# Will this change to a Trainium2 kernel pass its check?

The kernel runs 3 model parts in a row (beit, qwen317, starcoder3) on the 8 cores of one Trainium2 chip. It is written with Tile and Bass and kept as a source tree under src/, which a build step joins into one file. The check builds it, runs it in the instruction-level simulator with the race detector on, and compares the outputs with a reference. The source before the change passes.

## The change

~~~diff
--- a/src/order/qwen.py
+++ b/src/order/qwen.py
@@ -19,9 +19,7 @@
     at = q_qkv.turn(k, at, 0)
     at = b_mlp.down(k, at, 0, 2, turned0, 2, (1,))
     at = q_attn.score(k, at, 0, n)
-    n = at.n
     at = q_qkv.product(k, at, 1, 9)
-    stream.issue(k, star.loads(k, 0, (s.pn, n + 1)), 2)
     n = at.n
     at = q_attn.turn(k, at, 0, u)
     turned1 = at.n
@@ -57,8 +55,10 @@
     return at, done, at.w - 1
 def mlp(k, at, attention_done, beit_down):
     nc, s = k.nc, k.s
-    stream.issue(k, star.loads(k, 1, attention_done), 3)
-    stream.issue(k, star.loads(k, 2, (s.pw, 2 * at.w)), 3)
+    stream.issue(k, qwen.loads(k, 4, ((s.got[13], 16),)), 5)
+    stream.issue(k, star.loads(k, 0, attention_done), 5)
+    stream.issue(k, star.loads(k, 1, None), 5)
+    stream.issue(k, star.loads(k, 2, (s.pw, 2 * at.w)), 5)
     step, turned = [at], []
     def turn(m, made):
         def stage():
@@ -81,9 +81,9 @@
     w = at.w
     for h in range(2):
         q_mlp.block(k, w, w, 1, 0, h, 14)
-    stream.issue(k, star.loads(k, 3, (s.pw, 2 * w + 2)), 4)
-    stream.issue(k, star.loads(k, 4, None), 4)
-    stream.issue(k, star.loads(k, 5, (s.pw, 2 * w + 4)), 4)
+    stream.issue(k, star.loads(k, 3, (s.pw, 2 * w + 2)), 6)
+    stream.issue(k, star.loads(k, 4, (s.sent[17], 16)), 6)
+    stream.issue(k, star.loads(k, 5, None), 6)
     norm.table(k)
     n = at.n
     step[0] = s_tok.arrive_sum(k, q_tok.leave(k, at, 0, 15), 0, n)
--- a/src/order/start.py
+++ b/src/order/start.py
@@ -23,6 +23,6 @@
     stream.issue(k, qwen.loads(k, 0))
     stream.issue(k, beit.mlp_loads(k))
     stream.issue(k, qwen.loads(k, 1), 4)
-    stream.issue(k, qwen.loads(k, 2), 2)
-    stream.issue(k, qwen.loads(k, 3, ((s.cp, 12), None)), 2)
+    stream.issue(k, qwen.loads(k, 2, ((s.got[30], 16),)), 5)
+    stream.issue(k, qwen.loads(k, 3, ((s.got[9], 16), (s.sent[10], 16), (s.cp, 12))), 6)
 
--- a/src/qwen317/plan.py
+++ b/src/qwen317/plan.py
@@ -37,11 +37,12 @@
         yield "qwgate0", half(0, "gate", 0), gates[1]
     elif part == 2:
         yield "qwgate1", half(0, "gate", 1), gates[0]
+    elif part == 3:
         for h in range(2):
             yield f"qwup{h}", half(1, "up", h), gates[h]
+        yield "qdown0", by_rows(t.qdown_w, ins["qwen317_w_down"], 0), gates[2]
     else:
-        for i in range(2):
-            yield f"qdown{i}", by_rows(t.qdown_w, ins["qwen317_w_down"], i), gates[i]
+        yield "qdown1", by_rows(t.qdown_w, ins["qwen317_w_down"], 1), gates[0]
 def small(k, eng):
     ins, t, sem = k.ins, k.t, k.s.vec2
     for i, n in enumerate(("cos", "sin")):
~~~

## Review

The change moves some weight loads, gates several on other semaphores and alters the trailing number of stream.issue. This first look asks what src/order/qwen.py does around the moved stream.issue lines, and which stages stand before and after them.

~~~text
$ cat -n src/order/qwen.py | sed -n '1,80p'
1	from src.beit import mlp as b_mlp
2	from src.beit.config import REST
3	from src.common import exchange, norm, stream
4	from src.common.warm import warm
5	from src.qwen317 import attention as q_attn, mlp as q_mlp, plan as qwen, qkv as q_qkv, tokens as q_tok
6	from src.starcoder3 import plan as star, tokens as s_tok
7	def attention(k, at, turned0, turned4):
8	    nc, s = k.nc, k.s
9	    u = at.soft
10	    at = q_qkv.product(k, at, 0, 8)
11	    at = q_qkv.rotate(k, at, 0)
12	    at = b_mlp.down(k, at, 0, 2, turned0, 2, (0,))
13	    b_mlp.table(k)
14	    one = at.n
15	    at = b_mlp.up(k, at, 1, 4)
16	    b_mlp.activate(k, 3, one, turned4)
17	    norm.table(k)
18	    n = at.n
19	    at = q_qkv.turn(k, at, 0)
20	    at = b_mlp.down(k, at, 0, 2, turned0, 2, (1,))
21	    at = q_attn.score(k, at, 0, n)
22	    n = at.n
23	    at = q_qkv.product(k, at, 1, 9)
24	    stream.issue(k, star.loads(k, 0, (s.pn, n + 1)), 2)
25	    n = at.n
26	    at = q_attn.turn(k, at, 0, u)
27	    turned1 = at.n
28	    at = b_mlp.turn(k, at, 3, one)
29	    at = q_attn.mix(k, at, 0, n)
30	    n = at.n - 1
31	    at = q_qkv.rotate(k, at, 1)
32	    for eng in (nc.scalar, nc.vector):
33	        for x in (5, 6):
34	            eng.wait_ge(s.sent[x], 16)
35	    at = q_attn.project(k, at, 0, n, 10)
36	    at = b_mlp.down(k, at, 1, 3, turned1, 2, (0,))
37	    n = at.n
38	    at = q_qkv.turn(k, at, 1)
39	    at = b_mlp.down(k, at, 1, 3, turned1, 2, (1,))
40	    at = q_attn.score(k, at, 1, n)
41	    b_mlp.table(k)
42	    two = at.n
43	    at = b_mlp.up(k, at, 2, 31)
44	    b_mlp.activate(k, 4, two, turned0)
45	    norm.table(k)
46	    at = q_tok.enter_sum(k, at, 0, 10)
47	    n = at.n
48	    at = q_attn.turn(k, at, 1, u + 2)
49	    turned2 = at.n
50	    at = b_mlp.turn(k, at, 4, two)
51	    at = q_tok.enter_finish(k, at, 0, 13)
52	    at = q_attn.mix(k, at, 1, n)
53	    n = at.n - 1
54	    at = q_attn.project(k, at, 1, n, 11)
55	    done = (s.pw, 2 * at.w)
56	    at = b_mlp.down(k, at, 2, 4, turned2, 30)
57	    return at, done, at.w - 1
58	def mlp(k, at, attention_done, beit_down):
59	    nc, s = k.nc, k.s
60	    stream.issue(k, star.loads(k, 1, attention_done), 3)
61	    stream.issue(k, star.loads(k, 2, (s.pw, 2 * at.w)), 3)
62	    step, turned = [at], []
63	    def turn(m, made):
64	        def stage():
65	            turned.append(step[0].n)
66	            step[0] = q_mlp.turn(k, step[0], m, made, 0)
67	        return stage
68	    w = at.w
69	    for i in range(2):
70	        for h in range(2):
71	            q_mlp.block(k, w + i, w, 0, i, h, 13, turn(0, w + 1) if i and h else None)
72	            if (i, h) == (0, 0):
73	                step[0] = q_tok.enter_sum(k, step[0], 1, 11)
74	            if (i, h) == (0, 1):
75	                norm.table(k)
76	                step[0] = q_tok.enter_finish(k, step[0], 1, 14)
77	    at = q_mlp.down(k, step[0]._replace(w=w + 2), 0, w + 1, turned[0], 10)
78	    q_attn.send(k, 15, 0, (at.w - 2, at.w - 1))
79	    nc.gpsimd.wait_ge(s.got[15], 16)
80	    b_mlp.send(k, 12, REST, [beit_down])
~~~

The lines show star load 0 at line 24 with a wait on s.pn, and the attention stages around it; line 22's n feeds the removed issue alone, since line 25 sets it again. Next question: what does the rest of the mlp function issue and in which order?

~~~text
$ cat -n src/order/qwen.py | sed -n '78,140p'
78	    q_attn.send(k, 15, 0, (at.w - 2, at.w - 1))
79	    nc.gpsimd.wait_ge(s.got[15], 16)
80	    b_mlp.send(k, 12, REST, [beit_down])
81	    w = at.w
82	    for h in range(2):
83	        q_mlp.block(k, w, w, 1, 0, h, 14)
84	    stream.issue(k, star.loads(k, 3, (s.pw, 2 * w + 2)), 4)
85	    stream.issue(k, star.loads(k, 4, None), 4)
86	    stream.issue(k, star.loads(k, 5, (s.pw, 2 * w + 4)), 4)
87	    norm.table(k)
88	    n = at.n
89	    step[0] = s_tok.arrive_sum(k, q_tok.leave(k, at, 0, 15), 0, n)
90	    def center():
91	        step[0] = s_tok.arrive_center(k, step[0], 0)
92	    q_mlp.block(k, w + 1, w, 1, 1, 0, 14, center)
93	    step[0] = s_tok.arrive_finish(k, step[0], 0, 17)
94	    q_mlp.block(k, w + 1, w, 1, 1, 1, 14, turn(1, w + 1))
95	    at = q_mlp.down(k, step[0]._replace(w=w + 2), 1, w + 1, turned[1], 11)
96	    nc.gpsimd.wait_ge(s.sent[12], 16)
97	    q_attn.send(k, 16, 1, (at.w - 2, at.w - 1))
98	    nc.gpsimd.wait_ge(s.pw, 2 * at.w)
99	    exchange.grant(k, 1)
100	    return at
~~~

The moved loads go through stream.issue with a trailing number; some issues in src/order/start.py give none. Question: what does src/common/stream.py do with that number, the gate and the tile?

~~~text
$ grep -rnE . src/common/stream.py
1:from src.common.sems import LOADS
2:def issue(k, loads, depth=LOADS):
3:    nc, ring = k.nc, k.s.ld
4:    for name, dmas, gate in loads:
5:        if gate is not None:
6:            nc.sync.wait_ge(*gate)
7:        for dst, src in dmas:
8:            i = k.dmas
9:            if i >= depth:
10:                nc.sync.wait_ge(ring[(i - depth) % LOADS], 16 * ((i - depth) // LOADS + 1))
11:            nc.sync.dma_start(dst, src).then_inc(ring[i % LOADS], 16)
12:            k.dmas = i + 1
13:        k.load[name] = (k.dmas - min(len(dmas), LOADS), k.dmas)
14:def landed(k, eng, *names):
15:    for name in names:
16:        for i in range(*k.load[name]):
17:            eng.wait_ge(k.s.ld[i % LOADS], 16 * (i // LOADS + 1))
18:def by_features(dst, w, h):
19:    rows = w.rearrange("(h p j) n -> h j p n", p=128, j=8)
20:    return [(dst[:, j, :], rows[h, j]) for j in range(8)]
21:def by_rows(dst, w, block, to=None):
22:    part = lambda b: slice(1024 * b, 1024 * b + 1024)
23:    rows = w.rearrange("(c p) n -> c p n", p=128)
24:    return [(dst[:, c, part(block if to is None else to)], rows[c, :, part(block)]) for c in range(rows.shape[0])]
~~~

The change rearranges the parts in src/qwen317/plan.py. Question: what do loads, gates, half and by_rows give there before the change?

~~~text
$ cat -n src/qwen317/plan.py | sed -n '1,80p'
1	from src.common import arena
2	from src.common.arena import stack
3	from src.common.stream import by_features, by_rows
4	from src.common.types import BF, F32
5	VECTORS = ("qwen317_g_a", "qwen317_g_m", "starcoder3_g_m", "starcoder3_b_m")
6	STARTS = (0, 16, 32, 56, 80)
7	A = arena.ACTS
8	ROWS = [
9	    *stack(4_160, 0, 9, ("qvec", [128, 80], BF), ("qvecf", [128, 80], F32), ("qms", [128, 2, 3], F32), ("qy", [128, 32, 16], BF)),
10	    *stack(arena.QWEN_W, 0, 3, ("qqkv_w", [128, 16, 512], BF), ("qo_w", [128, 2, 2048], BF)),
11	    *stack(arena.QWEN_W + 24_576, 0, 5, ("qgu_w", [128, 2, 16, 768], BF)),
12	    *stack(arena.QWEN_W + 73_728, 1, 5, ("qdown_w", [128, 6, 2048], BF)),
13	    *stack(arena.BEIT_W, 3, 3, ("qn", [128, 3, 128], F32), ("qsw", [128, 3, 128], F32), ("qv", [128, 3, 128], F32),
14	           ("qkt", [128, 3, 256], BF), ("qp", [128, 4, 256], BF)),
15	    *stack(A, 3, 3, ("qrot", [128, 2, 384], BF), ("qval", [128, 2, 128], BF), ("qpts", [128, 2, 512], BF), ("qmix", [128, 2, 256], BF)),
16	    *stack(arena.QWEN_W + 93_184, 0, 0, ("qgs", [128, 2, 2, 128], F32)),
17	    *stack(A + 62_720, 0, 3, ("qcg", [128, 2, 3, 128], F32), ("qsg", [128, 2, 3, 128], F32), ("qcs", [128, 2, 2, 64], BF), ("qg", [128, 2, 128], BF)),
18	    *stack(A + 62_720, 5, 9, ("qrows", [33, 3072], BF)),
19	    *stack(6_144, 2, 3, ("qz", [128, 256, 8], BF)),
20	    *stack(A + 42_752, 4, 5, ("qhall", [128, 256, 16], BF)),
21	    *stack(A + 50_944, 2, 5, ("qhs", [128, 32, 16], BF), ("qzs", [128, 32, 8], BF)),
22	    *stack(A + 52_480, 2, 6, ("qx", [128, 32, 16], F32)),
23	    *stack(A + 16_384, 3, 6, ("qgot", [128, 2, 2048], BF)),
24	    *stack(A + 30_720, 3, 6, ("qpart0", [128, 2048], BF)),
25	    *stack(A + 6_144, 3, 6, ("qpart1", [128, 2048], BF)),
26	    *stack(arena.BEIT_W, 5, 5, ("qact", [128, 2, 768], F32), ("qhr", [128, 2, 768], BF), ("qhidt", [128, 2, 768], BF)),
27	]
28	def loads(k, part, gates=(None, None)):
29	    ins, t = k.ins, k.t
30	    half = lambda i, n, h: by_features(t.qgu_w[:, i, 8 * h:8 * h + 8, :], ins[f"qwen317_w_{n}"], h)
31	    if part == 0:
32	        for n, a, b in (("q", 0, 256), ("k", 256, 384), ("v", 384, 512)):
33	            w = ins[f"qwen317_w_{n}"].rearrange("(h p j) n -> h p j n", p=128, j=8)
34	            yield f"qw{n}", [(t.qqkv_w[:, 8 * h:8 * h + 8, a:b], w[h]) for h in range(2)], gates[0]
35	    elif part == 1:
36	        yield "qo_w", by_rows(t.qo_w, ins["qwen317_w_o"], 0) + by_rows(t.qo_w, ins["qwen317_w_o"], 1), gates[0]
37	        yield "qwgate0", half(0, "gate", 0), gates[1]
38	    elif part == 2:
39	        yield "qwgate1", half(0, "gate", 1), gates[0]
40	        for h in range(2):
41	            yield f"qwup{h}", half(1, "up", h), gates[h]
42	    else:
43	        for i in range(2):
44	            yield f"qdown{i}", by_rows(t.qdown_w, ins["qwen317_w_down"], i), gates[i]
45	def small(k, eng):
46	    ins, t, sem = k.ins, k.t, k.s.vec2
47	    for i, n in enumerate(("cos", "sin")):
48	        eng.dma_start(t.qcs[:, i], ins[f"qwen317_{n}"].rearrange("(m t) d -> t m d", t=128)).then_inc(sem, 16)
49	    for i, n in enumerate(("g_qn", "g_kn")):
50	        eng.dma_start(t.qg[:, i], ins[f"qwen317_{n}"][:].unsqueeze(0).to_broadcast([128, 128])).then_inc(sem, 16)
51	def vec(k, name):
52	    i = VECTORS.index(name)
53	    return k.t.qvecf[:, STARTS[i]:STARTS[i + 1]]
54	def part(k, m):
55	    return (k.t.qpart0, k.t.qpart1)[m]
~~~

Star loads 0, 1, 4 and 5 get other gates, None for 1 and 5; loads 2 and 3 keep theirs. Question: what does each part of src/starcoder3/plan.py yield?

~~~text
$ grep -rnE . src/starcoder3/plan.py
1:from src.common import arena
2:from src.common.arena import stack
3:from src.common.stream import by_features, by_rows
4:from src.common.types import BF, F32
5:A, Q = arena.ACTS, arena.QWEN_W
6:ROWS = [
7:    *stack(14_848, 0, 9, ("srow", [1, 768], BF)),
8:    *stack(17_664, 0, 9, ("pick", [33, 32], BF)),
9:    *stack(Q, 4, 7, ("sup0_w", [128, 16, 768], BF)),
10:    *stack(arena.BEIT_W + 12_288, 5, 7, ("sup1_w", [128, 8, 768], BF)),
11:    *stack(Q + 24_576, 6, 7, *((f"sdown{i}_w", [128, 6, 1024], BF) for i in range(3))),
12:    *stack(A + 10_240, 5, 6, ("shall0", [128, 128, 24], BF)),
13:    *stack(A + 24_576, 5, 7, ("shall1", [128, 128, 24], BF)),
14:    *stack(A + 37_376, 5, 7, ("sx", [128, 32, 24], F32), ("shs", [128, 32, 24], BF)),
15:    *stack(Q + 86_016, 6, 7, ("shr", [128, 2, 768], BF)),
16:    *stack(A, 7, 7, ("spart", [128, 2, 3072], BF)),
17:    *stack(Q + 61_440, 6, 7, ("shidt", [128, 2, 768], BF)),
18:    *stack(A + 42_752, 7, 7, ("srows", [16, 6, 1024], BF)),
19:    *stack(Q + 73_728, 7, 7, ("sgot", [128, 2, 3072], BF)),
20:    *stack(arena.BEIT_W, 7, 7, *((f"sout{i}", [128, 1024 * n], BF) for i, n in enumerate((1, 2, 1, 1, 1)))),
21:]
22:PIECES = ((0, 1, 27), (1, 3, 28), (3, 4, 29), (4, 5, 32), (5, 6, 33))
23:UNDER_OUT = ("qact", "qhr", "qhidt", "qn", "qsw", "qv", "qkt", "qp", "bqkv_w", "bo_w", "bup_w", "bdown_w", "sup1_w")
24:def loads(k, part, gate):
25:    up, t = k.ins["starcoder3_w_up"], k.t
26:    if part < 2:
27:        chunks = [d for h in range(2) for d in by_features(t.sup0_w[:, 8 * h:8 * h + 8, :], up, h)]
28:        yield f"sup{part}", (chunks[:10], chunks[10:])[part], gate
29:    elif part == 2:
30:        yield "sup2", by_features(t.sup1_w, up, 2), gate
31:        yield "sbias", [(t.qrows[32:33, :], k.ins["starcoder3_b_down"][:].unsqueeze(0))], None
32:    else:
33:        i = part - 3
34:        yield f"sdown{i}", by_rows(getattr(t, f"sdown{i}_w"), k.ins["starcoder3_w_down"], i, 0), gate
35:def up_weight(k, j, cols):
36:    return k.t.sup0_w[:, j, cols] if j < 16 else k.t.sup1_w[:, j - 16, cols]
~~~

stream.issue makes the sync engine wait on each gate, then on the ring count for the given depth; None gives no gate wait. Changed part 3 puts qwup0, qwup1 and qdown0 behind three gates. Question: what offsets and eras does src/common/arena.py set?

~~~text
$ grep -rnE . src/common/arena.py
1:from types import SimpleNamespace
2:from src.common.types import BF, F32
3:SBUF = 212_640
4:FIXED, BEIT_W, ACTS, QWEN_W = 0, 18_432, 43_008, 113_664
5:def stack(offset, born, dies, *items):
6:    rows = []
7:    for name, shape, dtype in items:
8:        size = 4 if dtype is F32 else 2
9:        for d in shape[1:]:
10:            size *= d
11:        rows.append((name, shape, dtype, offset, -(-size // 32) * 32, born, dies))
12:        offset += -(-size // 32) * 32
13:    return rows
14:def check(rows):
15:    for i, (name, _, _, at, size, born, dies) in enumerate(rows):
16:        assert at + size <= SBUF, (name, at + size)
17:        for other, _, _, at2, size2, born2, dies2 in rows[:i]:
18:            assert name != other and (at + size <= at2 or at2 + size2 <= at or dies < born2 or dies2 < born), (name, other)
19:def place(nc, base, rows):
20:    check(rows)
21:    return SimpleNamespace(**{name: nc.alloc_sbuf_tensor_at(name, shape, dtype, offset=base + at) for name, shape, dtype, at, *_ in rows})
22:def wide(k, w):
23:    return k.psum[:, w % 2 * 1024:w % 2 * 1024 + 1024]
24:def narrow(k, n):
25:    b = 4 + n % 4
26:    return k.psum[:, b * 512:b * 512 + 512]
27:def narrow16(k, n):
28:    return narrow(k, n).bitcast(BF)
~~~

Candidate hazards: gates on got[30], got[9], sent[10], got[13], sent[17] and s.cp met by other increments; changed gates of star loads 0, 1, 4 and 5; sync order that blocks. Question: what does src/common/exchange.py do with got and sent?

~~~text
$ grep -rnE . src/common/exchange.py
1:def scatter(k, x, out, in_):
2:    return k.nc.gpsimd.remote_dma_broadcast_einops(
3:        out, in_, remote_sem=k.s.got[x], local_sem=k.s.sent[x], rearrange="R (S p) m f -> S (R p) m f", sizes={"p": 16})
4:def gather(k, x, out, in_):
5:    return k.nc.gpsimd.remote_dma_broadcast_einops(
6:        out, in_, remote_sem=k.s.got[x], local_sem=k.s.sent[x], repeat="R p m f -> S p m R f")
7:def grant(k, c):
8:    return k.nc.gpsimd.remote_sem_update_broadcast(remote_sem=k.s.credit[c], local_sem=k.s.credit_sent[c])
~~~

The tile users in the qwen multilayer part decide when qdown1 must be there. Question: what does src/qwen317/mlp.py do in block, turn and down?

~~~text
$ grep -rnE . src/qwen317/mlp.py
1:from src.common import project
2:from src.common.arena import wide
3:from src.common.matmul import accumulate, accumulate_begin
4:from src.common.stream import landed
5:from src.common.types import AF, OP
6:from src.qwen317.plan import part
7:def block(k, w, w_gate, m, i, h, x, between=None):
8:    nc, s, t = k.nc, k.s, k.t
9:    a, b = (0, 512, 768)[h:h + 2]
10:    bank, cols = wide(k, w)[:, a:b], slice(a, b)
11:    if h == 0:
12:        nc.tensor.wait_ge(s.got[x], 16)
13:        landed(k, nc.tensor, *(("qwgate0", "qwgate1"), ("qwup0", "qwup1"))[i])
14:        nc.tensor.wait_ge(s.fw[w % 2], 2 * (w // 2))
15:    left, right = lambda j: t.qhall[:, m * 128:m * 128 + 128, j], lambda j: t.qgu_w[:, i, j, cols]
16:    if between is not None:
17:        accumulate_begin(k, bank, left, right, 8)
18:        between()
19:    accumulate(k, bank, left, right, 16, first=8 * (between is not None)).then_inc(s.pw, 1)
20:    if i == 0:
21:        nc.scalar.wait_ge(s.pw, 2 * w + 1 + h)
22:        nc.scalar.activation(t.qact[:, m, cols], bank, AF.Silu).then_inc(s.fw[w % 2], 1)
23:    else:
24:        nc.vector.wait_ge(s.fw[w_gate % 2], 2 * (w_gate // 2) + 2)
25:        nc.vector.wait_ge(s.pw, 2 * w + 1 + h)
26:        nc.vector.tensor_tensor(t.qhr[:, m, cols], t.qact[:, m, cols], bank, op=OP.mult).then_inc(s.fw[w % 2], 1)
27:def turn(k, at, m, made, piece):
28:    project.turn(k, at.n, k.t.qhr[:, m, :], (range(4), range(4, 6))[piece], k.t.qhidt[:, m, :], (k.s.fw[made % 2], 2 * (made // 2) + 1 + piece))
29:    return at._replace(n=at.n + 1)
30:def down(k, at, m, made, turned, sent):
31:    nc, s, t = k.nc, k.s, k.t
32:    step = [at]
33:    def rest():
34:        n = step[0].n
35:        step[0] = turn(k, step[0], m, made, 1)
36:        nc.tensor.wait_ge(s.fn[n % 4], n // 4 + 1)
37:    nc.tensor.wait_ge(s.fn[turned % 4], turned // 4 + 1)
38:    for i in range(2):
39:        base = 1024 * i
40:        landed(k, nc.tensor, f"qdown{i}")
(44 lines in all)
~~~

Offsets read: sdown2 (Q+49,152 to Q+61,440) lies on the up half of qgu_w, and its pw wait is gone; qgs and qdown_w overlap under cp 12. Question: what does src/starcoder3/tokens.py send and wait for around exchange 17?

~~~text
$ grep -rnE . src/starcoder3/tokens.py
1:from src.common import exchange, first, norm
2:from src.common.arena import wide
3:from src.common.evac import by_act, by_dve
4:from src.common.types import OP
5:from src.qwen317.plan import vec
6:from src.qwen317.tokens import spread
7:from src.starcoder3.config import EPS, WIDTH
8:from src.starcoder3.plan import PIECES
9:def arrive_sum(k, at, m, n):
10:    nc, s, t = k.nc, k.s, k.t
11:    own = slice(16 * m, 16 * m + 16)
12:    nc.gpsimd.wait_ge(s.fn[n % 4], n // 4 + 1)
13:    nc.gpsimd.tensor_copy(t.sx[:, own, 16:], t.qy[:, own, :8]).then_inc(s.res, 1)
14:    nc.vector.tensor_copy(t.sx[:, own, :16], t.qy[:, own, :]).then_inc(s.nd, 1)
15:    nc.vector.wait_ge(s.res, m + 1)
16:    return norm.ln_sum(k, at._replace(dve=at.dve + 1), t.sx[:, own, :])
17:def arrive_center(k, at, m):
18:    return norm.ln_center(k, at, k.t.sx[:, 16 * m:16 * m + 16, :], WIDTH)
19:def arrive_finish(k, at, m, x):
20:    nc, s, t = k.nc, k.s, k.t
21:    own = slice(16 * m, 16 * m + 16)
22:    at = norm.ln_finish(k, at, vec(k, "starcoder3_g_m"), vec(k, "starcoder3_b_m"), WIDTH, EPS, t.shs[:, own, :])
23:    nc.gpsimd.wait_ge(s.nd, at.dve)
24:    exchange.gather(k, x, spread((t.shall0, t.shall1)[m][:]), t.shs[:, own, :].rearrange("p (m t) c -> p m (t c)", t=16))
25:    return at
26:def leave(k, at, m, i, x_in):
27:    nc, s, t, w = k.nc, k.s, k.t, at.w
28:    nc.tensor.wait_ge(s.fw[w % 2], 2 * (w // 2))
29:    for last in (False, True):
30:        if last:
31:            nc.tensor.wait_ge(s.got[x_in], 16)
32:        for h in range(2):
33:            bank = wide(k, w)[:16, 512 * h:512 * h + 512]
34:            cols = slice(1024 * i + 512 * h, 1024 * i + 512 * h + 512)
35:            if last:
36:                nc.tensor.matmul(bank, t.sel[:], t.sgot[:, m, cols], start=False, stop=True).then_inc(s.pw, 1)
37:            else:
38:                nc.tensor.matmul(bank, t.pick[:, 16 * m:16 * m + 16], t.qrows[:, cols], start=True, stop=False)
39:    for h in range(2):
40:        half = slice(512 * h, 512 * h + 512)
(45 lines in all)
~~~

Exchange 17 is sent by gpsimd once nd reaches at.dve of ln_finish; line 94 of src/order/qwen.py puts another up block on tensor after it. Question: which waits and engines do ln_sum and ln_center use in src/common/norm.py?

~~~text
$ grep -rnE . src/common/norm.py
1:from src.common.arena import narrow
2:from src.common.types import AF, AX, OP
3:from src.common.vectors import long, wide
4:def table(k):
5:    k.nc.scalar.preload_act_table_set("natural_log_exp_and_others")
6:def block(tile, o, t, c):
7:    return tile[:, o * c:(o + t) * c].rearrange("p (t c) -> p t c", c=c)
8:def across(k, n, step, o, t):
9:    nc, s = k.nc, k.s
10:    nc.tensor.wait_ge(s.fn[n % 4], n // 4)
11:    nc.tensor.wait_ge(s.nd, step)
12:    nc.tensor.matmul(narrow(k, n)[:, :t], k.t.ones[:], k.t.nsum[:, o:o + t], start=True, stop=True).then_inc(s.pn, 1)
13:def rstd(k, at, n, o, t, d, eps):
14:    nc, s = k.nc, k.s
15:    r = k.t.nrstd[:, o:o + t]
16:    nc.scalar.wait_ge(s.pn, n + 1)
17:    nc.scalar.activation(r, narrow(k, n)[:, :t], AF.Ln, bias=k.t.eps[:, eps:eps + 1], scale=1.0 / d).then_inc(s.fn[n % 4], 1)
18:    nc.scalar.wait_ge(s.fn[n % 4], n // 4 + 1)
19:    nc.scalar.activation(r, r, AF.Exp, scale=-0.5).then_inc(s.na, 1)
20:    nc.vector.wait_ge(s.na, at.norm + 1)
21:    return r
22:def ln_sum(k, at, x, o=0):
23:    nc, s = k.nc, k.s
24:    nc.vector.wait_ge(s.nd, at.dve)
25:    nc.vector.tensor_reduce(k.t.nsum[:, o:o + x.shape[1]], x, axis=AX.X, op=OP.add).then_inc(s.nd, 1)
26:    return at._replace(dve=at.dve + 1)
27:def ln_center(k, at, x, d, o=0, step=None):
28:    nc, s, n, q = k.nc, k.s, at.n, at.dve
29:    _, t, c = x.shape
30:    cent, sq = block(k.t.nx, o, t, c), block(k.t.nsq, o, t, c)
31:    across(k, n, step or q, o, t)
32:    nc.vector.wait_ge(s.pn, n + 1)
33:    nc.vector.scalar_tensor_tensor(cent, wide(narrow(k, n)[:, :t], c), -1.0 / d, x, op0=OP.mult, op1=OP.add).then_inc(s.fn[n % 4], 1)
34:    nc.vector.wait_ge(s.fn[n % 4], n // 4 + 1)
35:    nc.vector.tensor_tensor(sq, cent, cent, op=OP.mult).then_inc(s.nd, 1)
36:    nc.vector.wait_ge(s.nd, q + 1)
37:    nc.vector.tensor_reduce(k.t.nsum[:, o:o + t], sq, axis=AX.X, op=OP.add).then_inc(s.nd, 1)
38:    return at._replace(n=n + 1, dve=q + 2)
39:def ln_finish(k, at, g, b, d, eps, out, o=0, step=None):
40:    nc, s, n, q = k.nc, k.s, at.n, at.dve
(72 lines in all)
~~~

The gates sent[10] and got[13] need their senders, and sup0 overlaps qo_w and qqkv_w. Question: what do project and send in src/qwen317/attention.py wait for and read?

~~~text
$ cat -n src/qwen317/attention.py | sed -n '1,64p'
1	from src.common import exchange, project as pipe
2	from src.common.arena import narrow, narrow16
3	from src.common.evac import by_act
4	from src.common.softmax import peak, weigh
5	from src.common.stream import landed
6	from src.qwen317.plan import part
7	def score(k, at, m, turned):
8	    nc, s, t = k.nc, k.s, k.t
9	    wd = (m + 1) * 128
10	    nc.tensor.wait_ge(s.fn[turned % 4], turned // 4 + 1)
11	    nc.tensor.wait_ge(s.cp, 6)
12	    for e in range(2):
13	        n = at.n + e
14	        bank, p = narrow(k, n), t.qp[:, 2 * m + e, :wd]
15	        nc.tensor.wait_ge(s.fn[n % 4], n // 4)
16	        nc.tensor.matmul(bank[:, :wd], t.qkt[:, e, m * 128:wd], t.qkt[:, 2, :wd], start=True, stop=False)
17	        nc.tensor.matmul(bank[:, m * 128:wd], t.ident[:], t.mask[:], start=False, stop=True).then_inc(s.pn, 1)
18	        peak(k, at.soft + e, bank[:, :wd], (s.pn, n + 1), (s.fn[n % 4], 1), p)
19	    for e in range(2):
20	        n = at.n + e
21	        weigh(k, at.soft + e, (s.fn[n % 4], n // 4 + 1), t.qp[:, 2 * m + e, :wd])
22	    return at._replace(n=at.n + 2, soft=at.soft + 2)
23	def turn(k, at, m, u):
24	    nc, s, t, n, b = k.nc, k.s, k.t, at.n, m + 1
25	    bank = narrow16(k, n)
26	    nc.tensor.wait_ge(s.fn[n % 4], n // 4)
27	    nc.tensor.wait_ge(s.sp, u + 2)
28	    for e in range(2):
29	        for r in range(b):
30	            i = (e * b + r) * 128
31	            last = nc.tensor.transpose(bank[:, i:i + 128], t.qp[:, 2 * m + e, r * 128:r * 128 + 128], t.ident[:])
32	    last.then_inc(s.pn, 1)
33	    by_act(k, t.qpts[:, m, :256 * b], bank[:, :256 * b], (s.pn, n + 1), s.fn[n % 4])
34	    return at._replace(n=n + 1)
35	def mix(k, at, m, turned):
36	    nc, s, t, n, b = k.nc, k.s, k.t, at.n, m + 1
37	    nc.tensor.wait_ge(s.fn[n % 4], n // 4)
38	    nc.tensor.wait_ge(s.fn[turned % 4], turned // 4 + 1)
39	    for e in range(2):
40	        for r in range(b):
41	            i = (e * b + r) * 128
42	            last = nc.tensor.matmul(narrow(k, n)[:, e * 128:e * 128 + 128], t.qval[:, r, :], t.qpts[:, m, i:i + 128], start=r == 0, stop=r == m)
43	    last.then_inc(s.pn, 1)
44	    by_act(k, t.qmix[:, m, :], narrow(k, n)[:, :256], (s.pn, n + 1), s.fn[n % 4])
45	    return at._replace(n=n + 1)
46	def project(k, at, m, mixed, x, between=None):
47	    nc, s, t = k.nc, k.s, k.t
48	    landed(k, nc.tensor, "qo_w")
49	    nc.tensor.wait_ge(s.fn[mixed % 4], mixed // 4 + 1)
50	    w = at.w
51	    for i in range(2):
52	        base = 1024 * i
53	        pipe.down(k, w + i, lambda e: t.qmix[:, m, e * 128:e * 128 + 128],
54	                  lambda e, cols: t.qo_w[:, e, base + cols.start:base + cols.stop], 2, part(k, m)[:, base:base + 1024])
55	        if between is not None and i == 0:
56	            at = between(at)
57	    send(k, x, m, (w, w + 1))
58	    return at._replace(w=w + 2)
59	def send(k, x, m, ends):
60	    for w in ends:
61	        k.nc.gpsimd.wait_ge(k.s.fw[w % 2], 2 * (w // 2) + 2)
62	    exchange.scatter(k, x, k.t.qgot[:, m:m + 1, :], part(k, m)[:].unsqueeze(1))
~~~

The norm search stopped at line 40. Question: which instructions and waits stand in ln_finish, from line 39 on, before exchange 17 is sent?

~~~text
$ cat -n src/common/norm.py | sed -n '39,72p'
39	def ln_finish(k, at, g, b, d, eps, out, o=0, step=None):
40	    nc, s, n, q = k.nc, k.s, at.n, at.dve
41	    _, t, c = out.shape
42	    cent, sq = block(k.t.nx, o, t, c), block(k.t.nsq, o, t, c)
43	    across(k, n, step or q, o, t)
44	    nc.vector.wait_ge(s.nd, q)
45	    nc.vector.tensor_tensor(sq, cent, long(g, t), op=OP.mult).then_inc(s.nd, 1)
46	    r = rstd(k, at, n, o, t, d, eps)
47	    nc.vector.wait_ge(s.nd, q + 1)
48	    nc.vector.tensor_tensor(sq, sq, wide(r, c), op=OP.mult).then_inc(s.nd, 1)
49	    nc.vector.wait_ge(s.nd, q + 2)
50	    nc.vector.tensor_tensor(out, sq, long(b, t), op=OP.add).then_inc(s.nd, 1)
51	    return at._replace(n=n + 1, norm=at.norm + 1, dve=q + 3)
52	def rms_sum(k, at, x, o=0):
53	    nc, s, q = k.nc, k.s, at.dve
54	    _, t, c = x.shape
55	    sq = block(k.t.nsq, o, t, c)
56	    nc.vector.wait_ge(s.nd, q)
57	    nc.vector.tensor_tensor(sq, x, x, op=OP.mult).then_inc(s.nd, 1)
58	    nc.vector.wait_ge(s.nd, q + 1)
59	    nc.vector.tensor_reduce(k.t.nsum[:, o:o + t], sq, axis=AX.X, op=OP.add).then_inc(s.nd, 1)
60	    return at._replace(dve=q + 2)
61	def rms_finish(k, at, x, g, d, eps, out, o=0):
62	    nc, s, n, q = k.nc, k.s, at.n, at.dve
63	    _, t, c = x.shape
64	    across(k, n, q, o, t)
65	    if g is not None:
66	        xg = block(k.t.nx, o, t, c)
67	        nc.vector.tensor_tensor(xg, x, long(g, t), op=OP.mult).then_inc(s.nd, 1)
68	        x, q = xg, q + 1
69	    r = rstd(k, at, n, o, t, d, eps)
70	    nc.vector.wait_ge(s.nd, q)
71	    nc.vector.tensor_tensor(out, x, wide(r, c), op=OP.mult).then_inc(s.nd, 1)
72	    return at._replace(n=n + 1, norm=at.norm + 1, dve=q + 1)
~~~

ln_finish waits on nothing from a later tensor block. The question now is whether the check reports the sdown2 overwrite.

## Verdict

1. The change regates qwen and star weight loads. sdown2 loses (s.pw, 2w+4); sdown1 ahead of it waits for sent[17], and sdown2 has gate None.
2. Memory: qgu_w starts at Q+24,576; its up half is Q+49,152 to Q+73,728. sdown2 takes Q+49,152 to Q+61,440, up rows j 0 to 7.
3. Exchange 17 leaves in arrive_finish (src/order/qwen.py line 93), after nd of ln_finish, whose tensor, scalar and vector steps precede line 94. Line 94's block then reads up rows j 0 to 7, columns 512 to 768. gpsimd waits for none of it, so sent[17] does not order these reads before the sdown2 writes. Ring waits of depth 6 cover loads alone. The old pw 2w+4 did order them.
4. sdown0 keeps pw 2w+2, which covers the gate half, where sdown1 lies too. sup0 and sup1 wait for attention_done, after the qqkv_w and qo_w reads.
5. Deadlock: 10 and 17 are sent by stages that need no load behind their gates.
6. Open: depth 6 then 5 leaves one ring load unwaited by sync, where 4 then 2 left two before; weighed as lower. The detector likely reports the sdown2 overwrite.

Forecast: data race.

## The check

~~~text
tile_stack_beit_qwen317_starcoder3.py: 40 modules, 1470 lines
E   concourse.bass_interp.WorkerRaceCondition: Worker process crashed during simulation: 1 (exit code 1), 2 (exit code 1), 3 (exit code 1), 4 (exit code 1), 5 (exit code 1), 6 (exit code 1), 7 (exit code 1), 8 (exit code 1)
E   Worker 1 raised bass_rust.RaceCondition: Single-core race (core 0)
E   WRITE(timed_kernel/sdown2_w_185) without proper synchronization with prior op READ(timed_kernel/qgu_w_151) which is PE instruction #729, but this WRITE is only synchronized with PE instructions through #728. The current op is SDMA packets on HWDGE queue of SP (qSPDynamicHW) engines 0,1,2,3,4,5,6,7,8,9,10,11,12,13,14,15 (#114 on engine 0).
E   Prior Instruction I-2409 :  PE Matmult out=[dt.float32@psum_set+512:[[4096, 128], [1, 256]]] in=[dt.bfloat16@timed_kernel/qgu_w_151_set+12800:[[24576, 128], [1, 256]], dt.bfloat16@timed_kernel/qhall_169_set+2048:[[4096, 128], [16, 128]]] start_tensor_calc=True stop_tensor_calc=False tile_size=(128, 128) tile_position=(0, 0)  layer=timed_kernel
E   Current Instruction I-2308 :  SP DMACopy wait:S[ld8]>=176 out=[dt.bfloat16@timed_kernel/sdown2_w_185_set:[[6144, 128], [1, 1024]]] in=[dt.bfloat16@starcoder3_w_down_set+2048:[[3072, 128], [1, 1024]]] queue=qSPDynamicHW mode=Copy oob_is_err=True cce_op=AluOpType.bypass single_packet=False ant_dge_precooked=True  update:S[ld4]+=16 layer=timed_kernel
E   Prior READ AP: PhysicalAccessPattern(ap=[[24576, 128], [1, 256]], offset=12800, dtype=dt.bfloat16, dynamic_ap_info=None, memref='timed_kernel/qgu_w_151', memsetref='timed_kernel/qgu_w_151_set', shape_register=None, bass_ap=None)
E   Current WRITE AP: PhysicalAccessPattern(ap=[[6144, 128], [1, 1024]], offset=0, dtype=dt.bfloat16, dynamic_ap_info=None, memref='timed_kernel/sdown2_w_185', memsetref='timed_kernel/sdown2_w_185_set', shape_register=None, bass_ap=None)
E   Shadow view of prior READ:1124
E   Shadow view of current WRITE:1257
E   Prior Instruction Traceback:
E     File "test_sim_stack_beit_qwen317_starcoder3.py", line 1161, in test_tile_stack_beit_qwen317_starcoder3
E       _rtest()
E     File "test_sim_stack_beit_qwen317_starcoder3.py", line 867, in test_tile_stack_beit_qwen317_starcoder3
E       _ret = tile_stack_beit_qwen317_starcoder3_kernel(tc, ins, outs)
E     File "src/main.py:14, in tile_stack_beit_qwen317_starcoder3_kernel
E       schedule__run(tc, ins, outs)
E     File "src/schedule.py:24, in schedule__run
E       at = order_qwen__mlp(k, at, *before)
E     File "src/order/qwen.py:94, in order_qwen__mlp
E       qwen317_mlp__block(k, w + 1, w, 1, 1, 1, 14, turn(1, w + 1))
E     File "src/qwen317/mlp.py:17, in qwen317_mlp__block
E       common_matmul__accumulate_begin(k, bank, left, right, 8)
E     File "src/common/matmul.py:11, in common_matmul__accumulate_begin
E       k.nc.tensor.matmul(out, left(j), right(j), start=j == 0, stop=False)
E   Current Instruction Traceback:
E     File "test_sim_stack_beit_qwen317_starcoder3.py", line 1161, in test_tile_stack_beit_qwen317_starcoder3
E       _rtest()
E     File "test_sim_stack_beit_qwen317_starcoder3.py", line 867, in test_tile_stack_beit_qwen317_starcoder3
E       _ret = tile_stack_beit_qwen317_starcoder3_kernel(tc, ins, outs)
E     File "src/main.py:14, in tile_stack_beit_qwen317_starcoder3_kernel
E       schedule__run(tc, ins, outs)
E     File "src/schedule.py:24, in schedule__run
E       at = order_qwen__mlp(k, at, *before)
E     File "src/order/qwen.py:86, in order_qwen__mlp
E       common_stream__issue(k, starcoder3_plan__loads(k, 5, None), 6)
E     File "src/common/stream.py:11, in common_stream__issue
E       nc.sync.dma_start(dst, src).then_inc(ring[i % common_sems__LOADS], 16)
E   caused by RuntimeError: in instruction I-2308: OpDebugInfo(OpDebugInfoData { op_name: None, tensorizer_id: None, filename: Some("tile_stack_beit_qwen317_starcoder3.py"), lineno: Some(77), bass_funcname: Some("common_stream__issue"), kernel_name: Some("test_tile_stack_beit_qwen317_starcoder3:timed_kernel"), 
E   (The other workers' errors are in this exception's `raised`, and on stderr.)
1 failed
~~~

## Finding the cause

The message answers the question: the check reports the sdown2 overwrite, by tensor instruction 729 against the load of line 86 in src/order/qwen.py. This run is to find out whether the former pw gate on that load alone makes the kernel pass.

The race detector names a write of sdown2_w from src/order/qwen.py line 86 that is ordered with tensor instructions up to 728, while instruction 729, the first matmul of accumulate_begin in q_mlp.block at line 94, reads qgu_w. That block reads the up half, Q+49,152 to Q+73,728, and sdown2_w lies at Q+49,152 to Q+61,440. The change gave star.loads(k, 5) the gate None in place of (s.pw, 2 * w + 4), the count that line 94's block ends on. The sync engine then goes by the sent[17] gate of sdown1 and the ring counts. Exchange 17 leaves at line 93, before line 94's matmuls, so its sent count orders none of them before the load.

~~~diff
--- a/src/order/qwen.py
+++ b/src/order/qwen.py
@@ -83,7 +83,7 @@
         q_mlp.block(k, w, w, 1, 0, h, 14)
     stream.issue(k, star.loads(k, 3, (s.pw, 2 * w + 2)), 6)
     stream.issue(k, star.loads(k, 4, (s.sent[17], 16)), 6)
-    stream.issue(k, star.loads(k, 5, None), 6)
+    stream.issue(k, star.loads(k, 5, (s.pw, 2 * w + 4)), 6)
     norm.table(k)
     n = at.n
     step[0] = s_tok.arrive_sum(k, q_tok.leave(k, at, 0, 15), 0, n)
~~~

The kernel likely passes. The sync engine holds sdown2 until pw reaches 2w+4, when line 94's block has read the up half, and the deeper queues and other gates stay as the change set them. The ring load left unwaited between depth 6 and depth 5 is the remaining risk, as a semaphore race.

~~~text
tile_stack_beit_qwen317_starcoder3.py: 40 modules, 1470 lines
Relative error of output 0 in the simulator: 3.404e-03
Relative error of output 1 in the simulator: 4.942e-03
Relative error of output 2 in the simulator: 5.508e-03
1 passed
~~~

## Why

In src/order/qwen.py the change took the gate (s.pw, 2 * w + 4) off star.loads(k, 5), which fills sdown2_w. That tile shares bytes with the up half of qgu_w, which q_mlp.block at line 94 still reads. The load ahead, star.loads(k, 4), waited on sent[17], but exchange 17 is issued at line 93, and its count covers none of line 94's matmuls. The race detector named the sdown2_w write against PE instruction 729, synchronized only through 728. Restoring that one gate, with the change's other edits kept, made the check pass, which isolates the cause. In these runs the sdown2_w load held with its own wait for the pw count that the last block reading those bytes ends on, and raced without it, behind a wait for a send issued before that block.

Read before the verdict: src/order/qwen.py:1-80, src/order/qwen.py:78-140, src/qwen317/plan.py:1-80, src/qwen317/attention.py:1-64, src/common/norm.py:39-72.
